# Will this change to a Trainium2 kernel pass its check?

The kernel runs 3 model parts in a row (fnetb, mingru, cerebras) on the 8 cores of one Trainium2 chip. It is written with Tile and Bass and kept as a source tree under src/, which a build step joins into one file. The check builds it, runs it in the instruction-level simulator with the race detector on, and compares the outputs with a reference. The source before the change passes.

## The change

~~~diff
--- a/src/cerebras/cache.py
+++ b/src/cerebras/cache.py
@@ -5,7 +5,7 @@
 FULL = 8
 KEY_CHUNKS = (8, 4)
 RAW = [("raw_key", 0), ("raw_key", 1), ("raw_key", 2), ("raw_key", 3), ("raw_val", 0), ("raw_val", 1), ("raw_val", 2),
-       ("raw_key", 0), ("raw_val", 0), ("raw_val", 1), ("raw_low", 0), ("raw_low", 1)]
+       ("raw_key", 0), ("raw_wa", 0), ("raw_wa", 1), ("raw_wa", 2), ("raw_wa", 3)]
 def one_head(env, source, shared):
     parity = env.consts.parity(env.nc.sync)
     if shared:
--- a/src/cerebras/plan.py
+++ b/src/cerebras/plan.py
@@ -6,7 +6,7 @@
     "keys_shared": ("key", 32768, [64, 128], BF16),
     "raw_key": ("key", 32768, [16, 128], BF16, 4),
     "raw_val": ("val", 36864, [16, 128], BF16, 3),
-    "raw_low": ("val", 12288, [16, 128], BF16, 2),
+    "raw_wa": ("wa", 18432, [16, 128], BF16, 4),
     "values": ("val", 0, [4, 4, 128], BF16, 12),
     "w_q": ("wa", 0, [BLOCKS, 256], BF16),
     "w_k": ("wa", 6144, [BLOCKS, 256], BF16),
--- a/src/fnetb/norm_a.py
+++ b/src/fnetb/norm_a.py
@@ -9,7 +9,7 @@
     with env.exchange.open(x1[:, OTHER, :]) as port:
         moments, rstd = mean_and_rstd(env, x, EPS)
         center(env, [normed[:, c * CHUNK : (c + 1) * CHUNK] for c in range(2)], x, moments, rstd)
-        for _ in range(3):
+        for _ in range(2):
             keep_columns(env)
         outs = [x1[:, OWN, m * P : (m + 1) * P] for m in range(BLOCKS)]
         turn_out(env, normed[:], outs, 0, "fnetb_g_a0", "fnetb_b_a0")
--- a/src/fnetb/norm_b.py
+++ b/src/fnetb/norm_b.py
@@ -1,6 +1,7 @@
 from src.common.env import ALU
 from src.common.halves import add_halves
 from src.common.norms import mean_and_rstd
+from src.common.vectors import keep_columns
 from src.fnetb.config import CHUNK, EPS
 def norm_b(env):
     nc = env.nc
@@ -10,5 +11,6 @@
     moments, rstd = mean_and_rstd(env, [total[:, c * CHUNK : (c + 1) * CHUNK] for c in range(2)], EPS)
     nc.vector.scalar_tensor_tensor(total[:], total[:], moments[:, 0:1], gain[:], ALU.subtract, ALU.mult)
     nc.vector.scalar_tensor_tensor(y[:], total[:], rstd[:], bias[:], ALU.mult, ALU.add)
+    keep_columns(env)
     env.put(y0=y)
 
--- a/src/schedule.py
+++ b/src/schedule.py
@@ -54,23 +54,23 @@
     ("c.load", values_in(5, 9)),
     ("f.columns", lambda env: spread_columns(env, 7, 0)),
     ("f.columns", lambda env: spread_columns(env, 2, 1)),
-    ("f.columns", lambda env: spread_columns(env, 3, 2)),
     ("f.norm_a", norm_a),
-    ("f.rows", fnetb_loads.spread_rows),
     ("table", table(ACT.Gelu_apprx_tanh)),
-    ("c.bias", cerebras_loads.pick_biases),
-    ("m.place", lambda env: env.consts.spread_place(7)),
     ("f.up", fnetb_block.up),
     ("f.down", fnetb_block.down),
+    ("f.rows", fnetb_loads.spread_rows),
+    ("m.place", lambda env: env.consts.spread_place(7)),
     ("table", table(ACT.Silu)),
-    ("c.keys", keys_turned(0, "aaa")),
+    ("c.keys", keys_turned(0, "aa")),
+    ("f.columns", lambda env: spread_columns(env, 3, 2)),
     ("f.norm_b", norm_b),
-    ("warm", warm(30, 1)),
+    ("warm", warm(8, 1)),
     ("m.norm_a", lambda env: mingru_norms.norm_a(env, None)),
     ("m.scans", scans_and_ends),
     ("m.side", side_branch),
     ("m.weigh", weigh_scans),
-    ("c.keys", keys_turned(3, "aaaaaa")),
+    ("c.keys", keys_turned(2, "aaaaaa")),
+    ("c.bias", cerebras_loads.pick_biases),
     ("warm", warm(10, 1)),
     ("m.start", start_states),
     ("c.load", keys_in(7, 8)),
@@ -79,24 +79,25 @@
     ("m.finish", finish_scans),
     ("m.out", out_proj),
     ("hold", hold("m.theirs")),
-    ("m.norm_m", lambda env: mingru_norms.norm_m(env, keys_turned(9, "aaa"))),
-    ("c.load", keys_in(10, 12)),
-    ("c.load", keys_in(8, 10)),
-    ("c.load", values_in(0, 3)),
-    ("c.load", cerebras_loads.load_up),
+    ("m.norm_m", lambda env: mingru_norms.norm_m(env, keys_turned(8, "aaaa"))),
+    ("c.load", keys_in(8, 12)),
+    ("c.load", values_in(0, 5)),
+    ("c.load", values_in(9, 11)),
     ("m.gate_up", mingru_block.gate_up),
     ("c.clear", clear_spread),
     ("m.down", mingru_block.down),
     ("c.clear", cerebras_norms.clear_slots),
-    ("c.keys", keys_turned(12, "adadada")),
+    ("c.keys", keys_turned(12, "aaaaaa")),
     ("c.hand_over", hand_over),
-    ("c.keys", keys_turned(19, "adada")),
+    ("c.keys", keys_turned(18, "dadada")),
     ("warm", warm(24)),
     ("c.norm_a", cerebras_norms.norm_a),
     ("hold", hold("x")),
-    ("c.load", values_in(9, 12)),
-    ("c.load", values_in(3, 5)),
+    ("c.load", values_in(11, 12)),
     ("c.load", cerebras_loads.load_out),
+    ("f.store", lambda env: store_tokens(env, 0, env.get("y0")[:])),
+    ("m.store", lambda env: store_tokens(env, 1, env.get("y1")[:])),
+    ("c.load", cerebras_loads.load_up),
     ("c.query", query_and_key),
     ("c.query", spread_query),
     ("c.new", new_scores),
@@ -119,8 +120,6 @@
     ("c.norm_m", cerebras_norms.norm_m),
     ("hold", hold("x2")),
     ("c.load", cerebras_loads.load_down),
-    ("f.store", lambda env: store_tokens(env, 0, env.get("y0")[:])),
-    ("m.store", lambda env: store_tokens(env, 1, env.get("y1")[:])),
     ("c.up", cerebras_block.up),
     ("c.down", cerebras_block.down),
     ("warm", warm(16)),
~~~

## Review

The diff reorders and regroups keys_turned, values_in and keys_in in src/schedule.py, and it puts chunks 8 to 11 of RAW in src/cerebras/cache.py on a new plan entry raw_wa in zone wa. From that first hunk: how does cache.py fill the raw tiles, and from which chunk is each group turned?

~~~text
$ cat -n src/cerebras/cache.py | sed -n '1,80p'
1	from concourse import bass
2	from src.common.env import ACT, P
3	from src.common.turns import turn_blocks
4	QUADS = 4
5	FULL = 8
6	KEY_CHUNKS = (8, 4)
7	RAW = [("raw_key", 0), ("raw_key", 1), ("raw_key", 2), ("raw_key", 3), ("raw_val", 0), ("raw_val", 1), ("raw_val", 2),
8	       ("raw_key", 0), ("raw_val", 0), ("raw_val", 1), ("raw_low", 0), ("raw_low", 1)]
9	def one_head(env, source, shared):
10	    parity = env.consts.parity(env.nc.sync)
11	    if shared:
12	        return source[bass.ds(parity * 64, 64), 1:2, :, :].rearrange("n o t e -> (n o) t e")
13	    return source[:, bass.ds(parity * 2, 1), :, :].rearrange("n o t e -> (n o) t e")
14	def load_values(env, chunks):
15	    n = 4 * QUADS
16	    for chunk in chunks:
17	        tile = env.arena.take("cerebras.values", chunk)
18	        env.live.setdefault("values", {})[chunk] = tile
19	        shared = chunk >= FULL
20	        first = n * (chunk - FULL * shared)
21	        head = one_head(env, env.ins["cerebras_v_past"], shared)[first : first + n]
22	        rows = head.rearrange("(g s) (i j) e -> s i g (j e)", s=4, j=4)
23	        env.stream.load(tile, [(tile[s * 32 : (s + 1) * 32].rearrange("p g j e -> p g (j e)"), rows[s]) for s in range(4)])
24	def load_keys(env, chunks):
25	    for chunk in chunks:
26	        name, slot = RAW[chunk]
27	        tile = env.arena.take(f"cerebras.{name}", slot)
28	        env.live.setdefault("raw_keys", {})[chunk] = tile
29	        shared = chunk >= KEY_CHUNKS[0]
30	        head = one_head(env, env.ins["cerebras_k_past"], shared)
31	        if shared:
32	            first = 16 * (chunk - KEY_CHUNKS[0])
33	            pieces = [(tile[h * 64 : (h + 1) * 64], head[:, h * 64 + first : h * 64 + first + 16, :]) for h in range(2)]
34	        else:
35	            pieces = [(tile[:], head[:, 16 * chunk : 16 * (chunk + 1), :])]
36	        env.stream.load(tile, pieces)
37	def turn_keys(env, groups, engines):
38	    keys, raw = env.live.setdefault("keys", {}), env.get("raw_keys")
39	    for group, engine in zip(groups, engines, strict=True):
40	        chunk, half = divmod(group, 2)
41	        head = int(chunk >= KEY_CHUNKS[0])
42	        if head not in keys:
43	            keys[head] = env.arena.take(("cerebras.keys_full", "cerebras.keys_shared")[head])
44	        turned = turn_blocks(env, 6 + group % 2, [raw[chunk][:, 8 * half + t, :] for t in range(8)], "keys")
45	        first = 8 * (group - 2 * KEY_CHUNKS[0] * head)
46	        if head:
47	            out = keys[1][:].rearrange("p n (h t) -> p h n t", h=2)[:, :, :, first : first + 8]
48	            source = turned[:].rearrange("p t (h n) -> p h n t", h=2)
49	        else:
50	            out, source = keys[0][:, :, first : first + 8], turned[:].rearrange("p t n -> p n t")
51	        env.nc.vector.tensor_copy(out, source) if engine == "d" else env.nc.scalar.activation(out, source, ACT.Copy)
~~~

cache.py lines 24 to 36 take each chunk's raw tile by RAW[chunk], and lines 40 to 51 turn group g from chunk g // 2 into keys. The second hunk puts raw_wa at wa 18432. Which entries of the cerebras plan overlap wa from 18432 and val from 0?

~~~text
$ cat -n src/cerebras/plan.py | sed -n '1,60p'
1	from src.cerebras.config import BLOCKS, COLS, CORE_HIDDEN, HALF_WIDTH, HIDDEN_BLOCKS, WIDTH
2	from src.common.env import BF16, F32
3	STATS = 12
4	PLAN = {
5	    "keys_full": ("key", 0, [128, 128], BF16),
6	    "keys_shared": ("key", 32768, [64, 128], BF16),
7	    "raw_key": ("key", 32768, [16, 128], BF16, 4),
8	    "raw_val": ("val", 36864, [16, 128], BF16, 3),
9	    "raw_low": ("val", 12288, [16, 128], BF16, 2),
10	    "values": ("val", 0, [4, 4, 128], BF16, 12),
11	    "w_q": ("wa", 0, [BLOCKS, 256], BF16),
12	    "w_k": ("wa", 6144, [BLOCKS, 256], BF16),
13	    "w_v": ("wa", 12288, [BLOCKS, 256], BF16),
14	    "w_up": ("wa", 18432, [4, CORE_HIDDEN], BF16, BLOCKS // 4),
15	    "w_down": ("wa", 0, [2, WIDTH], BF16, HIDDEN_BLOCKS // 2),
16	    "spread_q": ("wb", 0, [6144], BF16),
17	    "spread_p0": ("wb", 12288, [4096], BF16),
18	    "spread_p1": ("wb", 20480, [2048], BF16),
19	    "w_o": ("wb", 24576, [BLOCKS, COLS], BF16),
20	    "head_bias": ("const", 6144, [2, 2], F32),
21	    "head_rows": ("const", 6176, [2, 128], BF16),
22	    "x": ("act", 0, [HALF_WIDTH], BF16),
23	    "normed": ("act", 21504, [WIDTH], BF16),
24	    "q": ("act", 3072, [2, 128], BF16),
25	    "k": ("act", 3584, [2, 128], BF16),
26	    "v": ("act", 4096, [2, 128], F32),
27	    "scratch": ("act", 5120, [128], F32),
28	    "h": ("act", 6144, [2, BLOCKS, 128], BF16),
29	    "weights": ("act", 12288, [4, 4, 32], BF16, 2),
30	    "mix": ("act", 14336, [2, 128], BF16),
31	    "mix_turned": ("act", 14848, [COLS], BF16),
32	    "all_mix": ("act", 15360, [8, COLS], BF16),
33	    "x2": ("act", 18432, [COLS], F32),
34	    "x2_short": ("act", 19200, [COLS + STATS], BF16),
35	    "all_x2": ("act", 19616, [8, COLS + STATS], BF16),
36	    "normed_m": ("act", 22912, [WIDTH], BF16),
37	    "h_m": ("act", 6144, [BLOCKS, 128], BF16),
38	    "hidden": ("act", 9216, [HIDDEN_BLOCKS, 128], BF16),
39	    "parts": ("act", 10752, [8, COLS], BF16),
40	    "partial": ("act", 26112, [WIDTH], BF16),
41	    "y": ("act", 3456, [COLS], BF16),
42	    "box": ("act", 19584, [8, COLS], BF16),
43	    "bias_down": ("const", 6720, [COLS], F32),
44	}
~~~

plan.py line 14 puts w_up at wa 18432, the start of the new raw_wa, and line 13 puts w_v at wa 12288. Who else lies in wa or in val: which entries in src/ name these regions, and where is each region's size set?

~~~text
$ grep -rnE '"(wa|val|key|wb|const)"' src
src/main.py:14:PLANS = {"const": CONST_PLAN, "fnetb": FNETB_PLAN, "mingru": MINGRU_PLAN, "cerebras": CEREBRAS_PLAN}
src/common/arena.py:5:    "const": (0, 8192),
src/common/arena.py:6:    "key": (8192, 49152),
src/common/arena.py:7:    "val": (57344, 49152),
src/common/arena.py:8:    "wa": (106496, 36864),
src/common/arena.py:9:    "wb": (143360, 36864),
src/common/consts.py:8:    "ident": ("const", 0, [P], BF16),
src/common/consts.py:9:    "ident32": ("const", 256, [P], F32),
src/common/consts.py:10:    "ones": ("const", 768, [P], BF16),
src/common/consts.py:11:    "place_row": ("const", 1024, [9], F32),
src/common/consts.py:12:    "columns_0": ("const", 1088, [count(COLUMNS[: CUTS[1]])], F32),
src/common/consts.py:13:    "columns_1": ("const", 1184, [count(COLUMNS[CUTS[1] : CUTS[2]])], F32),
src/common/consts.py:14:    "columns_2": ("const", 1280, [count(COLUMNS[CUTS[2] :])], F32),
src/common/consts.py:15:    "rows": ("const", 1536, [sum(n for _, n in ROWS)], BF16),
src/common/consts.py:16:    "minus_half": ("const", 7520, [1], F32),
src/common/consts.py:17:    "place_short": ("const", 7552, [9], BF16),
src/common/consts.py:18:    "place": ("const", 7584, [9], F32),
src/common/consts.py:21:    "column_rows_2": ("wb", 16384, [P * count(COLUMNS[CUTS[2] :])], BF16),
src/common/consts.py:24:    "early_rows": ("wb", 30208, [sum(n for _, n in EARLY_ROWS)], BF16),
src/fnetb/plan.py:4:    "x": ("key", 0, [2, WIDTH], BF16, 4),
src/fnetb/plan.py:5:    "width": ("key", 12288, [2, 2, WIDTH], BF16, 3),
src/fnetb/plan.py:6:    "time": ("key", 30720, [2, TOKENS], BF16),
src/fnetb/plan.py:7:    "turned_time": ("key", 34816, [TIME_BLOCKS, 256], BF16),
src/fnetb/plan.py:8:    "x_own": ("key", 38912, [WIDTH], BF16),
src/fnetb/plan.py:9:    "mixed": ("key", 40448, [BLOCKS, 256], BF16),
src/fnetb/plan.py:10:    "w_up": ("val", 0, [2, HALF_HIDDEN], BF16, BLOCKS // 2),
src/fnetb/plan.py:11:    "w_down": ("val", 18432, [4, WIDTH], BF16, HIDDEN_BLOCKS // 4),
src/mingru/plan.py:5:    "w_f": ("wa", 0, [3, HALF_INNER], BF16, BLOCKS // 3),
src/mingru/plan.py:6:    "w_u": ("wa", 9216, [3, HALF_INNER], BF16, BLOCKS // 3),
src/mingru/plan.py:7:    "w_y": ("wa", 18432, [3, HALF_INNER], BF16, BLOCKS // 3),
src/mingru/plan.py:8:    "w_o": ("wa", 27648, [3, WIDTH], BF16, INNER_BLOCKS // 3),
src/mingru/plan.py:9:    "w_gate": ("wb", 0, [3, HALF_HIDDEN], BF16, BLOCKS // 3),
src/mingru/plan.py:10:    "w_up": ("wb", 12288, [3, HALF_HIDDEN], BF16, BLOCKS // 3),
src/mingru/plan.py:11:    "w_down": ("wb", 24576, [4, WIDTH], BF16, HIDDEN_BLOCKS // 4),
src/mingru/plan.py:12:    "keep": ("val", 0, SCAN, F32),
src/mingru/plan.py:13:    "feed": ("val", 6144, SCAN, F32),
src/mingru/plan.py:14:    "prefix": ("val", 12288, SCAN, F32),
src/mingru/plan.py:15:    "side": ("val", 0, SCAN, BF16),
src/mingru/plan.py:16:    "trail": ("val", 3072, SCAN, BF16),
src/mingru/plan.py:17:    "products": ("const", 7648, [3, INNER_BLOCKS], F32),
(62 lines in all)
~~~

arena.py lines 5 to 9 show the regions, and raw_wa ends at 18432 + 4 * 4096 = 34816 of wa's 36864 bytes. wa also holds mingru w_y and w_o; column_rows_2 and early_rows lie in wb with mingru w_up and w_down. How does src/schedule.py, from the diff, order loads and spreads?

~~~text
$ cat -n src/schedule.py | sed -n '24,103p'
24	from src.mingru.out_proj import out_proj
25	from src.mingru.recurrence import finish_scans, side_branch, weigh_scans
26	def keys_in(first, last):
27	    return lambda env: load_keys(env, range(first, last))
28	def keys_turned(first, engines):
29	    return lambda env: turn_keys(env, range(first, first + len(engines)), engines)
30	def values_in(first, last):
31	    return lambda env: load_values(env, range(first, last))
32	def hold(mark):
33	    return lambda env: env.stream.hold(mark)
34	def table(function):
35	    return lambda env: load_table(env, function)
36	def warm(products, bank=7):
37	    return lambda env: warm_up(env, products, bank)
38	STAGES = (
39	    ("f.load", fnetb_loads.load_transform),
40	    ("short", lambda env: env.stream.shorten()),
41	    ("f.load", fnetb_loads.load_up),
42	    ("f.load", fnetb_loads.load_down),
43	    ("m.load", mingru_loads.load_gates),
44	    ("warm", warm(36)),
45	    ("f.turn", turn_time),
46	    ("f.mix_time", mix_time),
47	    ("f.mix_width", mix_width),
48	    ("c.load", keys_in(0, 2)),
49	    ("m.load", mingru_loads.load_side_and_out),
50	    ("c.load", keys_in(2, 4)),
51	    ("m.load", mingru_loads.load_gate),
52	    ("c.load", keys_in(4, 7)),
53	    ("m.load", mingru_loads.load_up_and_down),
54	    ("c.load", values_in(5, 9)),
55	    ("f.columns", lambda env: spread_columns(env, 7, 0)),
56	    ("f.columns", lambda env: spread_columns(env, 2, 1)),
57	    ("f.columns", lambda env: spread_columns(env, 3, 2)),
58	    ("f.norm_a", norm_a),
59	    ("f.rows", fnetb_loads.spread_rows),
60	    ("table", table(ACT.Gelu_apprx_tanh)),
61	    ("c.bias", cerebras_loads.pick_biases),
62	    ("m.place", lambda env: env.consts.spread_place(7)),
63	    ("f.up", fnetb_block.up),
64	    ("f.down", fnetb_block.down),
65	    ("table", table(ACT.Silu)),
66	    ("c.keys", keys_turned(0, "aaa")),
67	    ("f.norm_b", norm_b),
68	    ("warm", warm(30, 1)),
69	    ("m.norm_a", lambda env: mingru_norms.norm_a(env, None)),
70	    ("m.scans", scans_and_ends),
71	    ("m.side", side_branch),
72	    ("m.weigh", weigh_scans),
73	    ("c.keys", keys_turned(3, "aaaaaa")),
74	    ("warm", warm(10, 1)),
75	    ("m.start", start_states),
76	    ("c.load", keys_in(7, 8)),
77	    ("c.load", cerebras_loads.load_q),
78	    ("c.load", cerebras_loads.load_kv),
79	    ("m.finish", finish_scans),
80	    ("m.out", out_proj),
81	    ("hold", hold("m.theirs")),
82	    ("m.norm_m", lambda env: mingru_norms.norm_m(env, keys_turned(9, "aaa"))),
83	    ("c.load", keys_in(10, 12)),
84	    ("c.load", keys_in(8, 10)),
85	    ("c.load", values_in(0, 3)),
86	    ("c.load", cerebras_loads.load_up),
87	    ("m.gate_up", mingru_block.gate_up),
88	    ("c.clear", clear_spread),
89	    ("m.down", mingru_block.down),
90	    ("c.clear", cerebras_norms.clear_slots),
91	    ("c.keys", keys_turned(12, "adadada")),
92	    ("c.hand_over", hand_over),
93	    ("c.keys", keys_turned(19, "adada")),
94	    ("warm", warm(24)),
95	    ("c.norm_a", cerebras_norms.norm_a),
96	    ("hold", hold("x")),
97	    ("c.load", values_in(9, 12)),
98	    ("c.load", values_in(3, 5)),
99	    ("c.load", cerebras_loads.load_out),
100	    ("c.query", query_and_key),
101	    ("c.query", spread_query),
102	    ("c.new", new_scores),
103	    ("table", table(ACT.Exp)),
~~~

schedule.py line 53 issues m.load up_and_down before the column spreads of lines 55 to 57, and the diff puts spread_columns(3, 2) after f.down and spread_rows after it too. From the call in line 59: which rows does spread_rows in the fnetb loads spread, and on which banks?

~~~text
$ cat -n src/fnetb/loads.py | sed -n '1,70p'
1	from src.common.env import P
2	from src.common.vectors import spread_row
3	def load_transform(env):
4	    take, ins, stream = env.arena.take, env.ins, env.stream
5	    time, x, width = take("fnetb.time"), env.arena.take_all("fnetb.x"), env.arena.take_all("fnetb.width")
6	    stream.load(time, [(time[:, i, :], ins[name][:, :]) for i, name in enumerate(("fnetb_cos_t", "fnetb_sin_t"))])
7	    rows = ins["fnetb_x"].rearrange("(p k) d -> p k d", p=P)
8	    for i, tile in enumerate(x):
9	        stream.load(tile, [(tile[:], rows[:, 2 * i : 2 * i + 2, :])])
10	    rows = [ins[name].rearrange("(p k) d -> p k d", p=P) for name in ("fnetb_cos_d", "fnetb_sin_d")]
11	    for i, tile in enumerate(width):
12	        stream.load(tile, [(tile[:, j], rows[j][:, 2 * i : 2 * i + 2, :]) for j in range(2)])
13	    env.put(time=time, x=x, width=width, x_own=env.consts.x_own)
14	def load_up(env):
15	    env.put(fnetb_w_up=env.stream.rows("fnetb.w_up", "fnetb_w_m0up"))
16	def load_down(env):
17	    env.put(fnetb_w_down=env.stream.rows("fnetb.w_down", "fnetb_w_m0down"))
18	def spread_rows(env):
19	    gain, bias = env.arena.take("fnetb.gain"), env.arena.take("fnetb.bias")
20	    spread_row(env, "fnetb_g_b0", gain, 5)
21	    spread_row(env, "fnetb_b_b0", bias, 6)
22	    env.put(fnetb_gain=gain, fnetb_bias=bias)
~~~

The moved hunks also shift keep_columns, spread_columns, spread_rows and pick_biases. From those names in the diff and column_rows_2 and early_rows in consts.py: where in src/ are they defined, called and read?

~~~text
$ grep -rnE 'keep_columns|column_rows|early_rows|columns_[012]|spread_columns|CUTS|COLUMNS|EARLY_ROWS|pick_biases|head_bias|head_rows' src
src/schedule.py:14:from src.common.vectors import spread_columns
src/schedule.py:55:    ("f.columns", lambda env: spread_columns(env, 7, 0)),
src/schedule.py:56:    ("f.columns", lambda env: spread_columns(env, 2, 1)),
src/schedule.py:57:    ("f.columns", lambda env: spread_columns(env, 3, 2)),
src/schedule.py:61:    ("c.bias", cerebras_loads.pick_biases),
src/common/consts.py:5:from src.common.vectors import COLUMNS, CUTS, EARLY_ROWS, ROWS, count, load_vectors
src/common/consts.py:12:    "columns_0": ("const", 1088, [count(COLUMNS[: CUTS[1]])], F32),
src/common/consts.py:13:    "columns_1": ("const", 1184, [count(COLUMNS[CUTS[1] : CUTS[2]])], F32),
src/common/consts.py:14:    "columns_2": ("const", 1280, [count(COLUMNS[CUTS[2] :])], F32),
src/common/consts.py:19:    "column_rows_0": ("act", 6144, [P * count(COLUMNS[: CUTS[1]])], BF16),
src/common/consts.py:20:    "column_rows_1": ("act", 18432, [P * count(COLUMNS[CUTS[1] : CUTS[2]])], BF16),
src/common/consts.py:21:    "column_rows_2": ("wb", 16384, [P * count(COLUMNS[CUTS[2] :])], BF16),
src/common/consts.py:24:    "early_rows": ("wb", 30208, [sum(n for _, n in EARLY_ROWS)], BF16),
src/common/vectors.py:4:COLUMNS = (
src/common/vectors.py:14:EARLY_ROWS = (("fnetb_g_b0", 768), ("fnetb_b_b0", 768))
src/common/vectors.py:15:CUTS = (0, 3, 7, len(COLUMNS))
src/common/vectors.py:21:    wide = [(name, n * P) for name, n in COLUMNS]
src/common/vectors.py:22:    parts = [(f"const.column_rows_{i}", wide[CUTS[i] : CUTS[i + 1]]) for i in range(3)]
src/common/vectors.py:23:    for tile, names in (("const.early_rows", EARLY_ROWS), *parts, ("const.rows", ROWS)):
src/common/vectors.py:38:def spread_columns(env, bank, part):
src/common/vectors.py:40:    first, last = CUTS[part : part + 2]
src/common/vectors.py:41:    sums = env.arena.bank("columns", bank, [count(COLUMNS[first:last])])
src/common/vectors.py:45:    for name, n in COLUMNS[first:last]:
src/common/vectors.py:52:def keep_columns(env):
src/fnetb/norm_a.py:5:from src.common.vectors import keep_columns
src/fnetb/norm_a.py:13:            keep_columns(env)
src/cerebras/plan.py:20:    "head_bias": ("const", 6144, [2, 2], F32),
src/cerebras/plan.py:21:    "head_rows": ("const", 6176, [2, 128], BF16),
src/cerebras/loads.py:23:def pick_biases(env):
src/cerebras/loads.py:26:    bias, rows = env.arena.take("cerebras.head_bias"), env.arena.take("cerebras.head_rows", parts=1)
src/cerebras/loads.py:33:    env.put(head_bias=bias, head_rows=rows)
src/cerebras/qkv.py:10:    nc, bias = env.nc, env.get("head_bias")
src/cerebras/qkv.py:19:    h, w_v, rows = env.get("cerebras_h", "cerebras_w_v", "head_rows")
~~~

loads.py lines 18 to 22 spread fnetb_g_b0 and fnetb_b_b0 on banks 5 and 6; consts.py line 24 keeps early_rows at wb 30208 and line 21 column_rows_2 at wb 16384. keep_columns is at vectors.py line 52. How do these functions read their rows, and does keep_columns pop in order?

~~~text
$ cat -n src/common/vectors.py | sed -n '1,75p'
1	from types import SimpleNamespace
2	from src.common.env import ACT, BF16, P
3	from src.common.products import every
4	COLUMNS = (
5	    ("fnetb_g_a0", 6), ("fnetb_b_a0", 6), ("fnetb_b_m0up", 12),
6	    ("mingru_g_a", 6), ("mingru_b_u", 6), ("mingru_b_f", 6), ("mingru_g_m", 6),
7	    ("cerebras_g_a", 12), ("cerebras_b_a", 12),
8	    ("cerebras_g_m", 12), ("cerebras_b_m", 12), ("cerebras_b_up", 6),
9	)
10	ROWS = (
11	    ("fnetb_b_m0down", 768), ("mingru_b_o", 768), ("cerebras_b_o", 192), ("cerebras_b_v", 384), ("cerebras_b_down", 192),
12	)
13	HEADS = ("cerebras_b_q", "cerebras_b_k")
14	EARLY_ROWS = (("fnetb_g_b0", 768), ("fnetb_b_b0", 768))
15	CUTS = (0, 3, 7, len(COLUMNS))
16	def count(columns):
17	    return sum(n for _, n in columns)
18	def load_vectors(env, engine):
19	    ins, take = env.ins, env.arena.take
20	    where, loads, tiles = {}, [], []
21	    wide = [(name, n * P) for name, n in COLUMNS]
22	    parts = [(f"const.column_rows_{i}", wide[CUTS[i] : CUTS[i + 1]]) for i in range(3)]
23	    for tile, names in (("const.early_rows", EARLY_ROWS), *parts, ("const.rows", ROWS)):
24	        tile = take(tile, parts=1)
25	        tiles.append(tile)
26	        at = 0
27	        for name, n in names:
28	            loads.append((tile[:, at : at + n], ins[name].rearrange("(o n) -> o n", o=1)))
29	            where[name] = (tile, at, n)
30	            at += n
31	    heads = take("const.heads", parts=6)
32	    loads += [(heads[3 * i : 3 * i + 3, :], ins[name].rearrange("(h e) -> h e", e=P)) for i, name in enumerate(HEADS)]
33	    sem = env.tc.alloc_semaphore("vectors")
34	    with env.tc.tile_critical(done={(sem, 16 * len(loads)): [tile[:] for tile in (*tiles, heads)]}):
35	        for out, in_ in loads:
36	            engine.dma_start(out=out, in_=in_).then_inc(sem, 16)
37	    return SimpleNamespace(where=where, heads=heads, waiting=[])
38	def spread_columns(env, bank, part):
39	    v = env.consts.vectors
40	    first, last = CUTS[part : part + 2]
41	    sums = env.arena.bank("columns", bank, [count(COLUMNS[first:last])])
42	    tile = env.arena.take(f"const.columns_{part}")
43	    v.waiting.append((tile, sums))
44	    at = 0
45	    for name, n in COLUMNS[first:last]:
46	        row, begin, size = v.where[name]
47	        for k in range(n):
48	            env.nc.tensor.matmul(sums[:, at + k : at + k + 1], row[:, begin:][:, every(n, k, 0, size)], env.consts.ones[:, :1],
49	                                 start=True, stop=True)
50	        v.where[name] = (tile, at, n)
51	        at += n
52	def keep_columns(env):
53	    tile, sums = env.consts.vectors.waiting.pop(0)
54	    env.nc.vector.tensor_copy(tile[:], sums[:])
55	def turn_heads(env, bank):
56	    turned = env.arena.bank("heads", bank, [2, 3], dtype=BF16)
57	    env.nc.tensor.transpose(turned[:].rearrange("p v h -> p (v h)"), env.consts.vectors.heads[:], env.consts.ident[:6, :6])
58	    return turned
59	def spread_row(env, name, out, bank):
60	    nc = env.nc
61	    n = out.shape[1]
62	    step = 384 if n % 384 == 0 else n
63	    for first in range(0, n, step):
64	        ps = env.arena.bank("spread_row", bank, [step])
65	        nc.tensor.matmul(ps[:], env.consts.ones[:], env.consts.row(name, first, step), start=True, stop=True)
66	        nc.scalar.activation(out[:, first : first + step], ps[:], ACT.Copy)
~~~

vectors.py lines 45 to 50 read rows in place and line 53 pops the oldest entry, so order 0, 1 then 2 survives; the rows of part 2 span wb 16384 to 30208, 54 * 128 * 2 bytes. mingru's wb weights are taken earlier. From env.arena in those lines: where does the arena place tiles and banks?

~~~text
$ cat -n src/common/arena.py | sed -n '1,80p'
1	from math import prod
2	from concourse import bass
3	from src.common.env import BF16, F32, P
4	ZONES = {
5	    "const": (0, 8192),
6	    "key": (8192, 49152),
7	    "val": (57344, 49152),
8	    "wa": (106496, 36864),
9	    "wb": (143360, 36864),
10	    "act": (180224, 30720),
11	    "zero": (210944, 384),
12	}
13	BANK_BYTES = 2048
14	BANKS = 8
15	SIZE = {BF16: 2, F32: 4}
16	class Arena:
17	    def __init__(self, tc, stack, plans):
18	        self.sbuf = stack.enter_context(tc.tile_pool(name="arena", bufs=1))
19	        self.psum = stack.enter_context(tc.tile_pool(name="banks", bufs=1, space=bass.MemoryType.PSUM))
20	        self.small_pool = stack.enter_context(tc.tile_pool(name="small", bufs=2))
21	        self.plan = {f"{layer}.{name}": spec for layer, plan in plans.items() for name, spec in plan.items()}
22	        for name, (zone, at, shape, dtype, *copies) in self.plan.items():
23	            need = prod(shape) * SIZE[dtype] * (copies[0] if copies else 1)
24	            assert at % 32 == 0 and at + need <= ZONES[zone][1], f"{name} does not fit in zone {zone}: {at} + {need}"
25	        self.serial = 0
26	    def label(self, name):
27	        self.serial += 1
28	        return f"{name.replace('.', '_')}_{self.serial}"
29	    def take(self, name, copy=0, parts=P):
30	        zone, at, shape, dtype, *copies = self.plan[name]
31	        assert copy < (copies[0] if copies else 1)
32	        offset = ZONES[zone][0] + at + copy * prod(shape) * SIZE[dtype]
33	        label = self.label(name)
34	        return self.sbuf.tile([parts, *shape], dtype, name=label, tag=label, offset=offset)
35	    def take_all(self, name):
36	        return [self.take(name, i) for i in range(self.plan[name][4])]
37	    def bank(self, name, bank, shape=(512,), dtype=F32, parts=P):
38	        assert prod(shape) * SIZE[dtype] <= (BANKS - bank) * BANK_BYTES
39	        label = self.label(f"ps_{name}")
40	        return self.psum.tile([parts, *shape], dtype, name=label, tag=label, offset=bank * BANK_BYTES)
41	    def small(self, tag, shape, dtype=F32, parts=P):
42	        return self.small_pool.tile([parts, *shape], dtype, name=tag, tag=tag)
~~~

arena.py lines 29 to 40 show that takes and banks go to two tile pools at fixed offsets. Open: wb rows under mingru loads, gain and bias in act, and banks 5, 6 and 3 after f.down. norm_b, from its hunk, calls add_halves of src/common/halves.py: in which banks does that file keep the own sums, and where are they read?

~~~text
$ cat -n src/common/halves.py | sed -n '1,50p'
1	from src.common.env import ACT, ALU, P
2	CHUNK = 384
3	WIDTH = 2 * CHUNK
4	OWN, OTHER = 0, 1
5	def half_sums(env, mine, theirs, part, rest=None, mark=None):
6	    nc = env.nc
7	    mine, theirs = env.arena.take(mine), env.arena.take(theirs)
8	    cols = [slice(c * CHUNK, (c + 1) * CHUNK) for c in range(2)]
9	    with env.exchange.open(theirs[:]) as port:
10	        for c in range(2):
11	            ps = env.arena.bank("other", 2 + c)
12	            part(ps[:, :CHUNK], OTHER, cols[c])
13	            if c:
14	                nc.scalar.activation(mine[:, cols[c]], ps[:, :CHUNK], ACT.Copy)
15	            else:
16	                nc.vector.tensor_copy(mine[:, cols[c]], ps[:, :CHUNK])
17	        port.go(port.swap(mine[:]))
18	        port.receive(16)
19	    if mark:
20	        spot = env.arena.small("spot", [1])
21	        env.marks.set(mark, nc.gpsimd.tensor_copy(spot[:], theirs[:, 0:1]))
22	    own = []
23	    for c in range(2):
24	        ps = env.arena.bank("own", 4 + c)[:, :CHUNK]
25	        part(ps, OWN, cols[c])
26	        if rest:
27	            rest(ps, cols[c])
28	        own.append(ps)
29	    return own, theirs
30	def add_halves(env, own, theirs, out):
31	    added = []
32	    for c, ps in enumerate(own):
33	        cols = slice(c * CHUNK, (c + 1) * CHUNK)
34	        added.append(env.nc.vector.tensor_tensor(out[:, cols], ps, theirs[:, cols], ALU.add))
35	    return added[0]
~~~

spread_rows, keep_columns and spread_columns share banks with f.down and norm_b. Which banks and which act bytes do the fnetb files use, and what precedes gain and bias in the fnetb plan?

~~~text
$ grep -rnE 'arena\.(take|bank)|add_halves|send_half|nc\.|put\(|"act"|with env|for .* in|def ' src/fnetb
src/fnetb/norm_a.py:7:def norm_a(env):
src/fnetb/norm_a.py:8:    x, x1, normed = env.get("mixed_x"), env.arena.take("fnetb.x1"), env.arena.take("fnetb.normed")
src/fnetb/norm_a.py:9:    with env.exchange.open(x1[:, OTHER, :]) as port:
src/fnetb/norm_a.py:11:        center(env, [normed[:, c * CHUNK : (c + 1) * CHUNK] for c in range(2)], x, moments, rstd)
src/fnetb/norm_a.py:12:        for _ in range(3):
src/fnetb/norm_a.py:14:        outs = [x1[:, OWN, m * P : (m + 1) * P] for m in range(BLOCKS)]
src/fnetb/norm_a.py:18:    env.put(x1=x1)
src/fnetb/plan.py:12:    "normed": ("act", 0, [WIDTH], BF16),
src/fnetb/plan.py:13:    "x1": ("act", 3072, [2, WIDTH], BF16),
src/fnetb/plan.py:14:    "hidden": ("act", 6144, [HIDDEN_BLOCKS, 2, 128], BF16),
src/fnetb/plan.py:15:    "mine": ("act", 12288, [WIDTH], BF16),
src/fnetb/plan.py:16:    "theirs": ("act", 15360, [WIDTH], BF16),
src/fnetb/plan.py:17:    "sum": ("act", 18432, [WIDTH], F32),
src/fnetb/plan.py:18:    "gain": ("act", 24576, [WIDTH], BF16),
src/fnetb/plan.py:19:    "bias": ("act", 26112, [WIDTH], BF16),
src/fnetb/plan.py:20:    "y": ("act", 27648, [WIDTH], BF16),
src/fnetb/block.py:5:def up(env):
src/fnetb/block.py:8:    hidden = env.arena.take("fnetb.hidden")
src/fnetb/block.py:9:    for i, (f, slots) in enumerate(own_first(HIDDEN_BLOCKS, OWN_FIRST)):
src/fnetb/block.py:10:        ps = env.arena.bank("up", i % 4, [slots.stop - slots.start, P])
src/fnetb/block.py:11:        accumulate(env, ps[:], [(w_up[k][:, every(HIDDEN_BLOCKS, f)], x1[:, slots, k * P : (k + 1) * P]) for k in range(BLOCKS)])
src/fnetb/block.py:12:        done = nc.scalar.activation(hidden[:, f, slots, :], ps[:], ACT.Gelu_apprx_tanh, bias=c.column("fnetb_b_m0up", f))
src/fnetb/block.py:15:    env.put(hidden=hidden)
src/fnetb/block.py:16:def down(env):
src/fnetb/block.py:18:    def part(out, slot, cols):
src/fnetb/block.py:19:        accumulate(env, out, [(hidden[:, f, slot, :], w_down[f][:, cols]) for f in range(HIDDEN_BLOCKS)])
src/fnetb/block.py:20:    def rest(out, cols):
src/fnetb/block.py:22:        for k in range(BLOCKS):
src/fnetb/block.py:25:    env.put(fnetb_sums=half_sums(env, "fnetb.mine", "fnetb.theirs", part, rest))
src/fnetb/loads.py:3:def load_transform(env):
src/fnetb/loads.py:4:    take, ins, stream = env.arena.take, env.ins, env.stream
src/fnetb/loads.py:5:    time, x, width = take("fnetb.time"), env.arena.take_all("fnetb.x"), env.arena.take_all("fnetb.width")
src/fnetb/loads.py:6:    stream.load(time, [(time[:, i, :], ins[name][:, :]) for i, name in enumerate(("fnetb_cos_t", "fnetb_sin_t"))])
src/fnetb/loads.py:8:    for i, tile in enumerate(x):
src/fnetb/loads.py:10:    rows = [ins[name].rearrange("(p k) d -> p k d", p=P) for name in ("fnetb_cos_d", "fnetb_sin_d")]
src/fnetb/loads.py:11:    for i, tile in enumerate(width):
src/fnetb/loads.py:12:        stream.load(tile, [(tile[:, j], rows[j][:, 2 * i : 2 * i + 2, :]) for j in range(2)])
src/fnetb/loads.py:13:    env.put(time=time, x=x, width=width, x_own=env.consts.x_own)
src/fnetb/loads.py:14:def load_up(env):
src/fnetb/loads.py:15:    env.put(fnetb_w_up=env.stream.rows("fnetb.w_up", "fnetb_w_m0up"))
(79 lines in all)
~~~

halves.py line 24 keeps the own sums in banks 4 and 5, and line 34 reads them in add_halves, while the diff puts spread_rows (bank 5) and then spread_place(7) between f.down and norm_b. Which engine finishes spread_place, and where in norm_b is add_halves called relative to fnetb_gain?

~~~text
$ grep -rnE 'place_short|place_row|spread_place|consts\.place|\.place\b|place\[|"place"|"const\.place|add_halves\(|fnetb_sums|fnetb_gain|fnetb\.sum|bank\("' src
src/schedule.py:62:    ("m.place", lambda env: env.consts.spread_place(7)),
src/common/halves.py:11:            ps = env.arena.bank("other", 2 + c)
src/common/halves.py:24:        ps = env.arena.bank("own", 4 + c)[:, :CHUNK]
src/common/halves.py:30:def add_halves(env, own, theirs, out):
src/common/tables.py:5:    ps = env.arena.bank("warm", bank, [192])
src/common/consts.py:11:    "place_row": ("const", 1024, [9], F32),
src/common/consts.py:17:    "place_short": ("const", 7552, [9], BF16),
src/common/consts.py:18:    "place": ("const", 7584, [9], F32),
src/common/consts.py:66:        self.place_row = env.arena.take("const.place_row", parts=1)
src/common/consts.py:67:        sem = env.tc.alloc_semaphore("place")
src/common/consts.py:68:        with env.tc.tile_critical(done={(sem, 32): [self.place_row[:], self.x_own[:]]}):
src/common/consts.py:70:            env.nc.scalar.dma_start(out=self.place_row[:], in_=table[bass.ds(number, 1), :]).then_inc(sem, 16)
src/common/consts.py:71:    def spread_place(self, bank):
src/common/consts.py:73:        short = arena.take("const.place_short", parts=1)
src/common/consts.py:74:        nc.vector.tensor_copy(short[:], self.place_row[:])
src/common/consts.py:75:        ps = arena.bank("place", bank, [9])
src/common/consts.py:77:        self.place = arena.take("const.place")
src/common/consts.py:78:        nc.vector.tensor_copy(self.place[:], ps[:])
src/common/vectors.py:41:    sums = env.arena.bank("columns", bank, [count(COLUMNS[first:last])])
src/common/vectors.py:56:    turned = env.arena.bank("heads", bank, [2, 3], dtype=BF16)
src/common/vectors.py:64:        ps = env.arena.bank("spread_row", bank, [step])
src/common/turns.py:12:    turned = [env.arena.bank("turn", bank + i, [(blocks + 1) // 2, P], BF16) for i in range(2)]
src/fnetb/block.py:10:        ps = env.arena.bank("up", i % 4, [slots.stop - slots.start, P])
src/fnetb/block.py:25:    env.put(fnetb_sums=half_sums(env, "fnetb.mine", "fnetb.theirs", part, rest))
src/fnetb/loads.py:22:    env.put(fnetb_gain=gain, fnetb_bias=bias)
src/fnetb/norm_b.py:7:    (own, theirs), gain, bias = env.get("fnetb_sums", "fnetb_gain", "fnetb_bias")
src/fnetb/norm_b.py:8:    total, y = env.arena.take("fnetb.sum"), env.arena.take("fnetb.y")
src/fnetb/norm_b.py:9:    env.marks.set("f.sums", add_halves(env, own, theirs, total))
src/fnetb/transform.py:15:    sums = [env.arena.bank("mix", 2 + j, [2, 256]) for j in range(3)]
src/fnetb/transform.py:27:    outs = [env.arena.bank("width", 5 + c) for c in range(2)]
src/mingru/chain.py:18:    nc, take, place = env.nc, env.arena.take, env.consts.place
src/mingru/chain.py:28:    nc.vector.tensor_scalar(ends[:, 1, :], either[:, 0, :], place[:, EVEN : EVEN + 1], None, ALU.mult)
src/mingru/chain.py:29:    nc.vector.scalar_tensor_tensor(ends[:, 1, :], either[:, 1, :], place[:, ODD : ODD + 1], ends[:, 1, :], ALU.mult, ALU.add)
src/mingru/chain.py:33:    nc, small, place = env.nc, env.arena.small, env.consts.place
src/mingru/chain.py:36:    before, after = (place[:, i : i + 3].unsqueeze(2).broadcast_to([P, 3, N]) for i in (BEFORE, NOT_BEFORE))
src/mingru/chain.py:48:    first = place[:, EVEN : EVEN + 2].unsqueeze(2).broadcast_to([P, 2, N])
src/mingru/chain.py:49:    second = place[:, ODD : ODD + 2].unsqueeze(2).broadcast_to([P, 2, N])
src/mingru/block.py:12:            ps.append(env.arena.bank("gate_up", bank, [slots.stop - slots.start, P]))
src/mingru/block.py:29:    add_halves(env, own, x1, x1)
src/mingru/recurrence.py:8:    ps = env.arena.bank("project", bank, [slots.stop - slots.start, P])
(51 lines in all)
~~~

consts.py lines 71 to 78 end spread_place in a vector tensor_copy out of bank 7, and norm_b.py line 9 calls add_halves only after that in stage order. Open: does Tile keep each engine in program order and make an overlapping bank tile wait for the old tile's last read?

~~~text
$ grep -rnE '[Dd]eadlock|program order|overlap.*(tile|wait|release)|releas.*(tile|slot|last)|in-order|reorder' docs
(library or docs, not printed)
~~~

02-tile.md answers in part: of tiles placed with offset=, line 48 says that a new tile is not written before the tiles written earlier on the same bytes have had their last use; of a manual_schedule region, line 206 says that the order as written has to be able to run: where the slot an instruction waits for is freed by nothing but an instruction written after it on its own engine, the compile ends in a deadlock. Whether this kernel keeps the written order was not shown and stays open. Does the check find the wait cycle around bank 5?

## Verdict

1. The change moves spread_rows and spread_place(7) from before f.up to between f.down and norm_b.
2. Before, spread_rows used banks 5 and 6 (loads.py 20-21) before half_sums took banks 4 and 5 for its own sums (halves.py 24). Those sums stay live until add_halves reads them (halves.py 34; norm_b.py 9).
3. Now the matmul of vectors.py 65 needs bank 5 while those sums are live, so it waits for the add_halves of norm_b. On the tensor engine, the product of spread_place likely stands behind it (consts.py 76 was not read).
4. On the vector engine, the tensor_copy of consts.py 78 needs that product and stands ahead of add_halves. The cycle is: row matmul, add_halves, place copy, place product, row matmul. Written order decides it; if Tile could reorder freely, it might escape, and that was not shown.
5. raw_wa ends at 34816 of 36864 (arena.py 8). The loads of raw_wa, of w_up and of values 9 to 11 follow the earlier users in stage order; the queue behaviour of stream.load was not read, so that stays open.
6. keep_columns pops 0, 1, 2 (vectors.py 53): the order survives. Rows in wb under mingru weights, and the moved stores, stay open with less weight.
7. The bank 5 cycle weighs most: deadlock.

Forecast: deadlock.

## The check

~~~text
tile_stack_fnetb_mingru_cerebras.py: 43 modules, 1458 lines
E   concourse.bass_interp.DeadlockException: Deadlock detected!
E   Tile mingru_w_up_55_481 (needed by I-5118, InstRemoteWaitInc from src/common/stream.py:18) is waiting for a slot of tag 'mingru_w_up_55' (without tag= or offset=, a tile's tag is its name) of pool 'arena' (bufs=1); live tiles on the bytes of that tag's free slots: const_column_rows_2_10_132.
E   Tile ps_spread_row_104_1158 (needed by I-1159, InstMatmult from src/common/vectors.py:65) is waiting for a slot of tag 'ps_spread_row_104' (without tag= or offset=, a tile's tag is its name) of pool 'banks' (bufs=1); live tiles on the bytes of that tag's free slots: ps_own_101_1135.
E   If tiles on the same bytes must be live at the same time, give one of them other bytes, for example with offset= or a larger ring window.
Core 0 deadlocked waiting for tile slot mingru_w_up_55_481 (space=SB, bytes=786432, tag=Some("mingru_w_up_55_arena_95")) in I-5118
Core 0 deadlocked waiting for tile slot ps_spread_row_104_1158 (space=PSUM, bytes=262144, tag=Some("ps_spread_row_104_banks_98")) in I-1159
(cores stuck: [0]; every core's waits and its program are in check.log)
1 failed
~~~

## Finding the cause

The message names ps_spread_row_104_1158 waiting for ps_own_101_1135 at vectors.py line 65, which fits the forecast cycle around bank 5; the wait of mingru_w_up on const_column_rows_2 stands beside it. Which further instructions does check.log list for that second wait?

~~~text
$ grep -rnE 'waiting|live tiles|blocked|I-1159|I-5118|column_rows_2|ps_own_101' check.log
2:Core 0, ins I-5119, InstNoOp from src/common/stream.py:18 deadlocked waiting for instruction I-5118, InstRemoteWaitInc from src/common/stream.py:18 to start in instruction I-5119
3:Core 0, ins I-484, BassTileCriticalSection from src/common/stream.py:18 deadlocked waiting for instruction I-5118, InstRemoteWaitInc from src/common/stream.py:18 to start in instruction I-484
4:Core 0, ins I-484, BassTileCriticalSection from src/common/stream.py:18 deadlocked waiting for instruction I-5119, InstNoOp from src/common/stream.py:18 to start in instruction I-484
5:Core 0, ins I-486, InstRemoteWaitInc from src/common/stream.py:18 deadlocked waiting for instruction I-5118, InstRemoteWaitInc from src/common/stream.py:18 to complete in instruction I-486
6:Core 0, ins I-486, InstRemoteWaitInc from src/common/stream.py:18 deadlocked waiting for instruction I-484, BassTileCriticalSection from src/common/stream.py:18 to start in instruction I-486
7:Core 0, ins I-5120, InstNoOp from src/common/stream.py:18 deadlocked waiting for instruction I-484, BassTileCriticalSection from src/common/stream.py:18 to start in instruction I-5120
8:Core 0, ins I-5120, InstNoOp from src/common/stream.py:18 deadlocked waiting for instruction I-486, InstRemoteWaitInc from src/common/stream.py:18 to start in instruction I-5120
9:Core 0, ins I-5121, InstRemoteWaitInc from src/common/stream.py:18 deadlocked waiting for instruction I-486, InstRemoteWaitInc from src/common/stream.py:18 to complete in instruction I-5121
10:Core 0, ins I-5121, InstRemoteWaitInc from src/common/stream.py:18 deadlocked waiting for instruction I-5120, InstNoOp from src/common/stream.py:18 to start in instruction I-5121
11:Core 0, ins I-5123, InstRemoteWaitInc from src/common/stream.py:18 deadlocked waiting for instruction I-5121, InstRemoteWaitInc from src/common/stream.py:18 to start in instruction I-5123
12:Core 0, ins I-5124, InstNoOp from src/common/stream.py:18 deadlocked waiting for instruction I-5120, InstNoOp from src/common/stream.py:18 to start in instruction I-5124
13:Core 0, ins I-5124, InstNoOp from src/common/stream.py:18 deadlocked waiting for instruction I-5123, InstRemoteWaitInc from src/common/stream.py:18 to start in instruction I-5124
14:Core 0, ins I-488, BassTileCriticalSection from src/common/stream.py:18 deadlocked waiting for instruction I-5123, InstRemoteWaitInc from src/common/stream.py:18 to start in instruction I-488
15:Core 0, ins I-488, BassTileCriticalSection from src/common/stream.py:18 deadlocked waiting for instruction I-5124, InstNoOp from src/common/stream.py:18 to start in instruction I-488
16:Core 0, ins I-490, InstRemoteWaitInc from src/common/stream.py:18 deadlocked waiting for instruction I-5123, InstRemoteWaitInc from src/common/stream.py:18 to complete in instruction I-490
17:Core 0, ins I-490, InstRemoteWaitInc from src/common/stream.py:18 deadlocked waiting for instruction I-488, BassTileCriticalSection from src/common/stream.py:18 to start in instruction I-490
[cut]
~~~

The message places the wait for mingru_w_up in an instruction from stream.py line 18. That file orders the weight loads. How does it queue the load of mingru_w_up?

~~~text
$ cat -n src/common/stream.py | sed -n '1,60p'
1	from src.common.env import P
2	from src.common.ordering import wait_for
3	FIRST_DEPTH, DEPTH = 8, 3
4	class Stream:
5	    def __init__(self, env):
6	        self.env = env
7	        self.ring = [env.tc.alloc_semaphore(f"stream_{i}") for i in range(FIRST_DEPTH)]
8	        self.turn = 0
9	        self.depth = FIRST_DEPTH
10	        self.holder = None
11	    def shorten(self):
12	        self.depth = DEPTH
13	    def hold(self, mark):
14	        self.holder = self.env.marks[mark]
15	    def load(self, tile, pieces):
16	        tc, sem = self.env.tc, self.ring[self.turn % self.depth]
17	        self.turn += 1
18	        with tc.tile_critical(done={(sem, 16 * len(pieces)): [tile[:]]}):
19	            section = tc.active_crit_inst
20	            for out, in_ in pieces:
21	                self.env.nc.sync.dma_start(out=out, in_=in_).then_inc(sem, 16)
22	        if self.holder is not None:
23	            wait_for(self.env, section, self.holder, "the stream is held")
24	            self.holder = None
25	    def rows(self, name, source, first=0, last=None):
26	        weight = name if isinstance(name, Weight) else Weight(self.env, name)
27	        rows = self.env.ins[source].rearrange("(p k) n -> p k n", p=P)
28	        for i in range(first, len(weight.tiles) if last is None else last):
29	            at = i * weight.per
30	            self.load(weight.tiles[i], [(weight.tiles[i][:], rows[:, at : at + weight.per, :])])
31	        return weight
32	class Weight:
33	    def __init__(self, env, name):
34	        self.tiles = env.arena.take_all(name)
35	        self.per = self.tiles[0].shape[1]
36	    def __getitem__(self, k):
37	        return self.tiles[k // self.per][:, k % self.per, :]
~~~

consts.py lines 71 to 78 hold spread_place, of which line 76 was not read. Which engine runs line 76?

~~~text
$ cat -n src/common/consts.py | sed -n '64,84p'
64	        number = self.number(env.nc.scalar)
65	        self.x_own = env.arena.take("fnetb.x_own")
66	        self.place_row = env.arena.take("const.place_row", parts=1)
67	        sem = env.tc.alloc_semaphore("place")
68	        with env.tc.tile_critical(done={(sem, 32): [self.place_row[:], self.x_own[:]]}):
69	            env.nc.scalar.dma_start(out=self.x_own[:], in_=env.ins["fnetb_x"][bass.ds(number * P, P), :]).then_inc(sem, 16)
70	            env.nc.scalar.dma_start(out=self.place_row[:], in_=table[bass.ds(number, 1), :]).then_inc(sem, 16)
71	    def spread_place(self, bank):
72	        nc, arena = self.env.nc, self.env.arena
73	        short = arena.take("const.place_short", parts=1)
74	        nc.vector.tensor_copy(short[:], self.place_row[:])
75	        ps = arena.bank("place", bank, [9])
76	        nc.tensor.matmul(ps[:], self.ones[:], short[:], start=True, stop=True)
77	        self.place = arena.take("const.place")
78	        nc.vector.tensor_copy(self.place[:], ps[:])
~~~

turns.py line 12, printed by the grep for banks, takes bank + i for two tiles. Which banks do turn_blocks and the functions beside it take?

~~~text
$ cat -n src/common/turns.py | sed -n '1,45p'
1	from src.common.env import ACT, ALU, BF16, P
2	from src.common.products import every
3	def turn_blocks(env, bank, blocks, name="turn"):
4	    rows = blocks[0].shape[0]
5	    turned = env.arena.bank(name, bank, [len(blocks), rows], BF16)
6	    for i, block in enumerate(blocks):
7	        env.nc.tensor.transpose(turned[:, i, :], block, env.consts.ident[:rows, :rows])
8	    return turned
9	def turn_out(env, row, outs, bank, gain, bias=None):
10	    nc, column = env.nc, env.consts.column
11	    blocks = len(outs)
12	    turned = [env.arena.bank("turn", bank + i, [(blocks + 1) // 2, P], BF16) for i in range(2)]
13	    for m, out in enumerate(outs):
14	        source = turned[m % 2][:, m // 2, :]
15	        nc.tensor.transpose(source, row[:, every(blocks, m)], env.consts.ident[:])
16	        scale, shift = column(gain, m), column(bias, m) if bias else None
17	        if m % 2:
18	            nc.scalar.activation(out, source, ACT.Identity, bias=shift if bias else 0.0, scale=scale)
19	        elif bias:
20	            nc.vector.tensor_scalar(out, source, scale, shift, ALU.mult, ALU.add)
21	        else:
22	            nc.vector.tensor_scalar(out, source, scale, None, ALU.mult)
~~~

stream.py lines 17 to 21 queue the loads in order, and consts.py line 76 is a tensor matmul, which closes the bank 5 cycle; turns.py shows turn_blocks on one bank. Which bank does the moved pick_biases take?

~~~text
$ cat -n src/cerebras/loads.py | sed -n '1,40p'
1	from concourse import bass
2	from src.common.env import P
3	from src.common.vectors import spread_row, turn_heads
4	def load_projection(env, name):
5	    tile = env.arena.take(f"cerebras.{name}")
6	    rows = env.ins[f"cerebras_{name}"].rearrange("(p k) n -> p k n", p=P)
7	    full = bass.ds(env.consts.parity(env.nc.sync) * (2 * P), P)
8	    env.stream.load(tile, [(tile[:, :, :P], rows[:, :, full]), (tile[:, :, P:], rows[:, :, P : 2 * P])])
9	    env.put(**{f"cerebras_{name}": tile})
10	def load_q(env):
11	    load_projection(env, "w_q")
12	def load_kv(env):
13	    load_projection(env, "w_k")
14	    load_projection(env, "w_v")
15	def load_out(env):
16	    tile = env.arena.take("cerebras.w_o")
17	    env.stream.load(tile, [(tile[:], env.ins["cerebras_w_o"].rearrange("(h p) n -> p h n", p=P))])
18	    env.put(cerebras_w_o=tile)
19	def load_up(env):
20	    env.put(cerebras_w_up=env.stream.rows("cerebras.w_up", "cerebras_w_up"))
21	def load_down(env):
22	    env.put(cerebras_w_down=env.stream.rows("cerebras.w_down", "cerebras_w_down"))
23	def pick_biases(env):
24	    nc, consts = env.nc, env.consts
25	    parity = consts.parity(nc.vector)
26	    bias, rows = env.arena.take("cerebras.head_bias"), env.arena.take("cerebras.head_rows", parts=1)
27	    heads = turn_heads(env, 6)
28	    nc.vector.tensor_copy(bias[:, :, 0:1], heads[:, :, bass.ds(parity * 2, 1)])
29	    nc.vector.tensor_copy(bias[:, :, 1:2], heads[:, :, 1:2])
30	    three = consts.row("cerebras_b_v")
31	    nc.vector.tensor_copy(rows[:, 0, :], three[:, bass.ds(parity * (2 * P), P)])
32	    nc.vector.tensor_copy(rows[:, 1, :], three[:, P : 2 * P])
33	    env.put(head_bias=bias, head_rows=rows)
34	def spread_bias_down(env):
35	    tile = env.arena.take("cerebras.bias_down")
36	    spread_row(env, "cerebras_b_down", tile, 7)
37	    env.put(bias_down=tile)
~~~

The own sums of f.down lie in banks 4 and 5. Which calls of spread_row, turn_heads and turn_blocks exist over src, and with which banks?

~~~text
$ grep -rnE 'spread_row\(|turn_heads\(|turn_blocks\(|half_sums\(|turn_out\(|spread_rows' src
src/schedule.py:61:    ("f.rows", fnetb_loads.spread_rows),
src/common/halves.py:5:def half_sums(env, mine, theirs, part, rest=None, mark=None):
src/common/vectors.py:55:def turn_heads(env, bank):
src/common/vectors.py:59:def spread_row(env, name, out, bank):
src/common/turns.py:3:def turn_blocks(env, bank, blocks, name="turn"):
src/common/turns.py:9:def turn_out(env, row, outs, bank, gain, bias=None):
src/common/norms.py:35:    turn_out(env, normed, out, bank, gain)
src/fnetb/norm_a.py:15:        turn_out(env, normed[:], outs, 0, "fnetb_g_a0", "fnetb_b_a0")
src/fnetb/block.py:25:    env.put(fnetb_sums=half_sums(env, "fnetb.mine", "fnetb.theirs", part, rest))
src/fnetb/loads.py:18:def spread_rows(env):
src/fnetb/loads.py:20:    spread_row(env, "fnetb_g_b0", gain, 5)
src/fnetb/loads.py:21:    spread_row(env, "fnetb_b_b0", bias, 6)
src/fnetb/transform.py:9:        ps = turn_blocks(env, i, [time[:, i, every(TIME_BLOCKS, k)] for k in range(TIME_BLOCKS)])
src/mingru/block.py:24:    env.put(mingru_sums=half_sums(env, "mingru.mine_m", "mingru.theirs_m", part))
src/mingru/out_proj.py:11:    own, theirs = half_sums(env, "mingru.mine", "mingru.theirs", part, rest, mark="m.theirs")
src/cerebras/mix.py:27:            t = turn_blocks(env, 6 + head, [out[:, head, :]])
src/cerebras/cache.py:44:        turned = turn_blocks(env, 6 + group % 2, [raw[chunk][:, 8 * half + t, :] for t in range(8)], "keys")
src/cerebras/loads.py:27:    heads = turn_heads(env, 6)
src/cerebras/loads.py:36:    spread_row(env, "cerebras_b_down", tile, 7)
src/cerebras/norms.py:18:    turn_out(env, normed[:], [h[:, 0, m, :] for m in range(BLOCKS)], 0, "cerebras_g_a", "cerebras_b_a")
src/cerebras/norms.py:31:    turn_out(env, normed[:], [h[:, m, :] for m in range(BLOCKS)], 0, "cerebras_g_m", "cerebras_b_m")
~~~

pick_biases uses bank 6 (loads.py 27 of cerebras) and the vector engine reads it at once; spread_row with 5 occurs at line 20 of the fnetb loads, while the own sums of f.down hold banks 4 and 5. Does the kernel pass once the gain row is spread in bank 7?

The build stops because ps_spread_row_104_1158 (vectors.py 65) waits for the bytes of ps_own_101_1135. half_sums takes own banks 4 + c (halves.py 24), and add_halves reads them in norm_b (norm_b.py 9). The change moved the f.rows line of schedule.py from before f.up to after f.down, so spread_row for fnetb_g_b0 asks for bank 5 (fnetb loads.py 20) while the second own sum is live. Its matmul waits for add_halves on the vector engine. Ahead of add_halves there stands the copy of spread_place (consts.py 78), which needs the tensor matmul of line 76, behind the row matmul. mingru_w_up waits for column_rows_2, read by spread_columns(3, 2) later on the stuck tensor engine, so that message likely follows from the first.

~~~diff
--- a/src/fnetb/loads.py
+++ b/src/fnetb/loads.py
@@ -17,7 +17,7 @@
     env.put(fnetb_w_down=env.stream.rows("fnetb.w_down", "fnetb_w_m0down"))
 def spread_rows(env):
     gain, bias = env.arena.take("fnetb.gain"), env.arena.take("fnetb.bias")
-    spread_row(env, "fnetb_g_b0", gain, 5)
+    spread_row(env, "fnetb_g_b0", gain, 7)
     spread_row(env, "fnetb_b_b0", bias, 6)
     env.put(fnetb_gain=gain, fnetb_bias=bias)
 
~~~

The build likely finishes, since the gain row in bank 7 no longer waits for the own sums, and the products of spread_place and spread_columns can follow. The wait of mingru_w_up then likely ends too. The run likely passes with outputs equal to the reference within tolerance.

~~~text
tile_stack_fnetb_mingru_cerebras.py: 43 modules, 1458 lines
Relative error of output 0 in the simulator: 3.581e-03
Relative error of output 1 in the simulator: 6.006e-03
Relative error of output 2 in the simulator: 7.166e-03
1 passed
~~~

## Why

The change moved spread_rows in src/schedule.py from before f.up to between f.down and norm_b. Its first row asked for bank 5, where half_sums (src/common/halves.py, line 24) had left the second own sum until add_halves in norm_b. The build stopped at ps_spread_row_104_1158 waiting for ps_own_101_1135. With that row in bank 7 and the rest of the change kept, the check passed. By the source, spread_place's vector copy closes the cycle: it needs a tensor product written after the row's matmul and is written before add_halves. The runs do not isolate that leg, since spread_rows and spread_place were moved together.

To carry away: the gain row in bank 5 held when it and spread_place stood before f.up, failed when both stood between f.down and norm_b, and held there in bank 7.

Read before the verdict: src/cerebras/cache.py:1-80, src/cerebras/plan.py:1-60, src/schedule.py:24-103, src/fnetb/loads.py:1-70, src/common/vectors.py:1-75, src/common/arena.py:1-80, src/common/halves.py:1-50.
